# Will this change to a Trainium2 kernel pass its check?

The kernel runs 4 model parts in a row (deberta, fastc, griffin, zamba) on the 8 cores of one Trainium2 chip. It is written with Tile and Bass and kept as a source tree under src/, which a build step joins into one file. The check builds it, runs it in the instruction-level simulator with the race detector on, and compares the outputs with a reference. The source before the change passes.

## The change

~~~diff
--- a/src/common/consts.py
+++ b/src/common/consts.py
@@ -24,9 +24,10 @@
     nc.gpsimd.affine_select(out=ident, in_=ident, pattern=[[-1, 128]], compare_op=mybir.AluOpType.not_equal, fill=1.0, base=0, channel_multiplier=1).then_inc(k.pool, 1)
     for name, value in (("ones", 1.0), ("ones32", 1.0), ("half", -0.5)):
         nc.vector.memset(k[name][:], value).then_inc(k.dve, 1)
-    nc.vector.memset(k["vrows2"][:], 0.0).then_inc(k.dve, 1)
+    for name in ("vrows2", "qz"):
+        nc.vector.memset(k[name][:], 0.0).then_inc(k.dve, 1)
     nc.vector.wait_ge(k.pool, 2)
     nc.vector.tensor_copy(out=k["rev"][0:104, :], in_=k["ident"][0:104, 0:104][:, ::-1]).then_inc(k.dve, 1)
     nc.vector.tensor_scalar(out=k["twice"][:], in0=ident, scalar1=2.0, scalar2=None, op0=mybir.AluOpType.mult).then_inc(k.dve, 1)
-    return 0, 0, 6, 2
+    return 0, 0, 7, 2
 
--- a/src/common/heads.py
+++ b/src/common/heads.py
@@ -4,17 +4,16 @@
 E = 64
 N = 96
 B = 6
-def attend(k, q, heads, keys, values, qT, p, pt, neg, pos, T, between):
+def attend(k, q, heads, keys, values, qz, p, pt, neg, pos, T, between):
     nc, st = k.nc, k["stat"]
     per = heads // 2
     psum = lambda h: k.ps[h % 2][0:T, :].rearrange("p (r x) -> p r x", x=128)[:, :, 0:N]
     turned = lambda h: k.bank16(4 + h % 2)[:, 0 : B * T].rearrange("p (c t) -> p c t", t=T)
     def score(h):
-        m, at = h // 2, E * (h % 2)
-        mine = keys[h // per]
+        m, mine = h // 2, keys[h // per]
         for half in range(2):
             r = slice(4 * half, 4 * half + 4)
-            mm = nc.tensor.matmul(psum(h)[:, r, :], lhsT=qT[at : at + E, m, :], rhs=mine[at : at + E, r, m % (per // 2), :], start=True, stop=True)
+            mm = nc.tensor.matmul(psum(h)[:, r, :], lhsT=qz[:, h, :], rhs=mine[:, r, m % (per // 2), :], start=True, stop=True)
         mm.then_inc(k.scored, 1)
     def maximum(h):
         top = st[0:T, h : h + 1]
--- a/src/deberta/attention.py
+++ b/src/deberta/attention.py
@@ -14,7 +14,7 @@
         if h in (3, 6, 9):
             k.nc.vector.wait_ge(k.got[4 + h // 3], 48)
         return k[f"pos{h // 3}"][0:T, h % 3, :]
-    heads.attend(k, 0, H, pair("keys"), pair("values"), k["qT"], pair("p"), pair("pt"), pair("s"), pos, T, between)
+    heads.attend(k, 0, H, pair("keys"), pair("values"), k["qz"], pair("p"), pair("pt"), pair("s"), pos, T, between)
     for i, (lo, w) in enumerate(HALVES):
         begin_rows(k, k.bank(i)[0:T, 0:w], k["x16"][0:T, lo : lo + w], k["row_bo"][:, lo : lo + w], k["ident"])
     n = heads.scale(k, counts[-1], 0, H, 1, k["mix"], T)
--- a/src/deberta/plan.py
+++ b/src/deberta/plan.py
@@ -1,5 +1,5 @@
 from src.common.arena import BF, F32, GA, GB, LAST, WORK
-from src.deberta.config import C, D, FF, OWN, T
+from src.deberta.config import C, D, FF, H, OWN, T
 def place(k):
     k.place_all(GA, [*[(f"keys{i}", (128, 8, C // 2, OWN), BF) for i in range(2)], *[(f"values{i}", (128, C, D // 2), BF) for i in range(2)]])
     k.place_all(GB, [(f"pos{j}", (128, 3, D), BF) for j in range(4)] + [(n, (1, D), BF) for n in ("row_bo", "row_bdown", "row_gm", "row_bm")])
@@ -12,7 +12,7 @@
     ("xT", (128, C, T), BF),
     *[(f"keys_own{i}", (128, C // 2, OWN), BF) for i in range(2)],
     *[(f"values_own{i}", (128, D // 2), BF) for i in range(2)],
-    ("qT", (128, C, T), BF),
+    ("qz", (128, H, T), BF),
     ("s0", (128, D), F32),
     ("s1", (128, D), F32),
     ("p0", (128, D), BF),
@@ -27,7 +27,7 @@
     ("wide_bm", (128, D), F32),
     ("hidT", (128, FF // 128, T), BF),
 ]
-MAIN = "x16 qT s0 s1 p0 p1 pt0 pt1 mix mixT norm x1T wide_gm wide_bm row_gm row_bm row_bo row_bdown hidT keys0 keys1 values0 values1 pos0 pos1 pos2 pos3 y0"
+MAIN = "x16 qz s0 s1 p0 p1 pt0 pt1 mix mixT norm x1T wide_gm wide_bm row_gm row_bm row_bo row_bdown hidT keys0 keys1 values0 values1 pos0 pos1 pos2 pos3 y0"
 def loads(ins):
     w = lambda n: ins["deberta_w_" + n]
     out = [[("", 0, D, w(n)[:, :])] for n in ("k", "q", "v", "o")]
--- a/src/deberta/qkv.py
+++ b/src/deberta/qkv.py
@@ -48,14 +48,17 @@
         bias = k["cols0"][:, m].unsqueeze(2).to_broadcast([128, 3, OWN])
         nc.vector.wait_ge(k.pe, p + 1 + at)
         nc.vector.tensor_tensor(out=k[f"keys_own{half}"][:], in0=ps, in1=bias, op=ALU.add).then_inc(k.dve, 1)
-        done[(k.dve, v + 3 + 2 * half)] = [k[f"keys_own{half}"][:]]
+        done[(k.dve, v + 3 + 3 * half)] = [k[f"keys_own{half}"][:]]
         half_ready(k, WQ, half)
         ps = by_feature(k, ws.view(FIRST + WQ, C, D), half, 0, T, 4 + half)
         bias = b8[:, m].unsqueeze(2).to_broadcast([128, 3, T])
         nc.vector.wait_ge(k.pe, p + 3 + 2 * half)
         nc.vector.wait_ge(k.dve, v + 2)
-        nc.vector.scalar_tensor_tensor(out=k["qT"][:, m, :], in0=ps[:, :, ::-1], scalar=0.125, in1=bias, op0=ALU.mult, op1=ALU.add).then_inc(k.dve, 1)
-    return p + 5, a, v + 6, g
+        for odd in range(2):
+            rows, first = slice(64 * odd, 64 * odd + 64), 6 * half + odd
+            out = k["qz"][rows, first : first + 5 : 2, :]
+            nc.vector.scalar_tensor_tensor(out=out, in0=ps[rows, :, ::-1], scalar=0.125, in1=bias[rows], op0=ALU.mult, op1=ALU.add).then_inc(k.dve, 1)
+    return p + 5, a, v + 8, g
 def values(k, n, ws, done):
     p, a, v, g = n
     nc, w = k.nc, ws.view(FIRST + WV, C, D)
--- a/src/deberta/sections.py
+++ b/src/deberta/sections.py
@@ -26,7 +26,7 @@
         n = qkv.turn_x(k, n)
         n = qkv.keys_queries(k, n, ws, done)
         n = qkv.values(k, n, ws, done)
-        close(k, done, n, "ident twice rev ones ones32 half cols0 stat x16 xT qT vrows vrows2 w0 w1 w2 banks0 banks1 banks2 banks3")
+        close(k, done, n, "ident twice rev ones ones32 half cols0 stat x16 xT qz vrows vrows2 w0 w1 w2 banks0 banks1 banks2 banks3")
     for half in range(2):
         gather(k, k[f"keys{half}"][:], k[f"keys_own{half}"][:], "R p m t -> S p R m t")
     for half in range(2):
--- a/src/fastc/attention.py
+++ b/src/fastc/attention.py
@@ -11,7 +11,7 @@
             counts.append(heads.scale(k, counts[-1], BEFORE, H, 0, k["fmix"], T))
         if h == 6:
             counts.append(heads.turn_back(k, counts[-1], H, 0, k["fmix"], k["fmixT"], k["ident"], bias, T))
-    heads.attend(k, BEFORE, H, pair("f_keys"), pair("f_values"), k["f_qT"], pair("f_p"), pair("f_pt"), None, None, T, between)
+    heads.attend(k, BEFORE, H, pair("f_keys"), pair("f_values"), k["f_qz"], pair("f_p"), pair("f_pt"), None, None, T, between)
     norm.begin_rows(k, k.bank(0)[0:T, :], k["fx"][0:T, :], row(k, "b_o"), k["ident"])
     n = norm.spread(k, counts[-1], k["wide_g"][0:T, :], row(k, "g_out"), 2)
     n = norm.spread(k, n, k["wide_b"][0:T, :], row(k, "b_out"), 3)
--- a/src/fastc/plan.py
+++ b/src/fastc/plan.py
@@ -16,7 +16,7 @@
     ("fraw", (128, 2, C, T), BF),
     ("ft1", (128, C, T), F32),
     ("ft2", (128, C, T), F32),
-    ("f_qT", (128, C, T), BF),
+    ("f_qz", (128, 2 * C, T), BF),
     ("f_keys_own", (128, C, OWN), BF),
     ("f_values_own", (128, D), BF),
     ("fu", (128, C, T), BF),
@@ -32,8 +32,8 @@
     ("f_pt1", (128, BLOCKS, T), BF),
 ]
 PREPARED = "vrows1 fropein frope4 cols1 rope rot"
-FIRST_PART = "y0 fx fnorm fhT fhid fraw ft1 ft2 f_qT f_diag f_rows cols1 rope rot"
-ATTENTION = "fx f_qT fmix fmixT wide_g wide_b f_p0 f_p1 f_pt0 f_pt1 f_keys0 f_keys1 f_values0 f_values1 f_rows cols1"
+FIRST_PART = "y0 fx fnorm fhT fhid fraw ft1 ft2 f_qz f_diag f_rows cols1 rope rot"
+ATTENTION = "fx f_qz fmix fmixT wide_g wide_b f_p0 f_p1 f_pt0 f_pt1 f_keys0 f_keys1 f_values0 f_values1 f_rows cols1"
 REST = "fx ftmp fnorm fhT fhid fu fu2 fsig wide_g wide_b y1 f_diag f_rows edge cols1"
 def row(k, name):
     i = ROWS.index(name)
--- a/src/fastc/qkv.py
+++ b/src/fastc/qkv.py
@@ -8,7 +8,7 @@
             mm = k.nc.tensor.matmul(ps[:, m, :], lhsT=w[:, c, m * 128 : m * 128 + 128], rhs=k["fhT"][:, c, :], start=c == 0, stop=c == C - 1)
     mm.then_inc(k.pe, 1)
     return ps
-def rotate(k, i, ps, out, lo, width, projected, rotated, v):
+def rotate(k, i, ps, outs, lo, width, projected, rotated, v):
     nc = k.nc
     at = COLS["b_q" if i == 0 else "b_k"]
     raw, rot = k["fraw"][:, i, :, :], k.bank(1)[:, 0 : C * T].rearrange("p (m t) -> p m t", t=T)
@@ -25,7 +25,9 @@
     nc.vector.wait_ge(k.pe, rotated)
     nc.vector.tensor_tensor(out=t2, in0=rot[:, :, lo : lo + width], in1=table(1), op=ALU.mult).then_inc(k.dve, 1)
     nc.vector.wait_ge(k.dve, v + 3)
-    nc.vector.tensor_tensor(out=out, in0=t1, in1=t2, op=ALU.add).then_inc(k.dve, 1)
+    for row, out in outs:
+        rows = slice(row, row + out.shape[0])
+        nc.vector.tensor_tensor(out=out, in0=t1[rows], in1=t2[rows], op=ALU.add).then_inc(k.dve, 1)
 def qkv(k, n, ws, done):
     p, a, v, g = n
     nc, wq, w = k.nc, ws.view(FIRST + QK, 2 * C, D), ws.view(FIRST + VO, 2 * C, D)
@@ -38,10 +40,10 @@
     mm.then_inc(k.pe, 1)
     nc.scalar.wait_ge(k.pe, p + 2)
     nc.scalar.copy(out=k["f_values_own"][0:OWN, :], in_=ps).then_inc(k.act, 1)
-    rotate(k, 1, keys, k["f_keys_own"][:], EDGE, OWN, p + 1, p + 3, v)
+    rotate(k, 1, keys, [(0, k["f_keys_own"][:])], EDGE, OWN, p + 1, p + 3, v)
     queries = project(k, wq[:, 0:C, :], 3)
-    rotate(k, 0, queries, k["f_qT"][:], 0, T, p + 4, p + 5, v + 4)
+    rotate(k, 0, queries, [(64 * i, k["f_qz"][64 * i : 64 * i + 64, i::2, :]) for i in range(2)], 0, T, p + 4, p + 5, v + 4)
     done[(k.dve, v + 4)] = [k["f_keys_own"][:]]
     done[(k.act, a + 1)] = [k["f_values_own"][:]]
-    return p + 5, a + 1, v + 8, g
+    return p + 5, a + 1, v + 9, g
 
--- a/src/fastc/sections.py
+++ b/src/fastc/sections.py
@@ -11,7 +11,8 @@
 def run(k, ws, past_deberta):
     nc = k.nc
     with section(k, "f_first") as done:
-        n = ffn.first_norm(k, (0, 0, 0, 0))
+        nc.gpsimd.memset(k["f_qz"][:], 0.0).then_inc(k.pool, 1)
+        n = ffn.first_norm(k, (0, 0, 0, 1))
         n = ffn.half_step(k, n, 24, ws, "f1", F1UP, F1DOWN, k["y0"])
         n = load.diagonals(k, n)
         n = ffn.normed(k, n, 6, True, "a")
--- a/src/zamba/inproj.py
+++ b/src/zamba/inproj.py
@@ -59,14 +59,14 @@
         mm = nc.tensor.matmul(ps, lhsT=k["z_diag"][:, TAPS * (4 + i) + j, :], rhs=k["z_up"][:, 4 + i, j : j + N], start=j == 0, stop=j == TAPS - 1)
     mm.then_inc(k.pe, 1)
     return ps
-def convolve_values(k, i):
-    nc, ps = k.nc, k.bank(4 + i)
-    for c in range(H):
+def convolve_values(k, h):
+    nc, ps = k.nc, k.bank(4 + h % 2)[:, 0:N]
+    for i in range(2):
         for j in range(TAPS):
-            lhsT = k["z_up"][:, c, 128 * i + j : 128 * i + j + 128]
-            mm = nc.tensor.matmul(ps[:, c * 128 : c * 128 + 128], lhsT=lhsT, rhs=k["z_diag"][:, TAPS * c + j, :], start=j == 0, stop=j == TAPS - 1)
+            lhsT = k["z_up"][:, h, 128 * i + j : 128 * i + j + 128]
+            mm = nc.tensor.matmul(ps[:, i * 128 : i * 128 + 128], lhsT=lhsT, rhs=k["z_diag"][:, TAPS * h + j, :], start=j == 0, stop=j == TAPS - 1)
     mm.then_inc(k.pe, 1)
-    return ps
+    return ps.rearrange("p (i e) -> p i e", i=2)
 def silu(k, out, src):
     k.nc.scalar.activation(out=out, in_=src, func=ACT.Silu).then_inc(k.act, 1)
 
--- a/src/zamba/order.py
+++ b/src/zamba/order.py
@@ -1,8 +1,8 @@
 from concourse import mybir
 from src.zamba import inproj, ssd
-from src.zamba.config import H
+from src.zamba.config import E, H
 ACT = mybir.ActivationFunctionType
-GAP, WEIGHT = (15, 17, 22, 27), (20, 25, 29, 31)
+GAP, WEIGHT, GATED = (15, 17, 22, 27), (20, 25, 29, 31), (33, 35, 36, 37)
 def run(k, ws, done):
     nc = k.nc
     pe, act, dve = (lambda e, c: e.wait_ge(k.pe, c)), (lambda e, c: e.wait_ge(k.act, c)), (lambda e, c: e.wait_ge(k.dve, c))
@@ -73,30 +73,42 @@
     weight(2)
     weight(3)
     ACTE.preload_act_table(ACT.Silu)
-    for i in range(2):
-        ps = inproj.convolve_values(k, i)
-        pe(ACTE, 19 + i)
-        inproj.silu(k, k["z_val"][:, i, :], ps)
+    def values(h, ready):
+        ps = inproj.convolve_values(k, h)
+        pe(ACTE, ready)
+        inproj.silu(k, k["z_val"][:, :, h * E : h * E + E], ps)
+    def gate_out(i, ready):
+        dve(ACTE, ready)
+        inproj.silu(k, k["z_gate"][:, i, :], k["z_tmp"][:, i, :])
+    def mix(h, values_at, free, ready, gate_at):
+        act(PE, values_at)
+        dve(PE, free)
+        ssd.mix(k, h)
+        pe(DVE, ready)
+        act(DVE, gate_at)
+        ssd.gated(k, h)
+    values(0, 19)
+    values(1, 20)
+    gate_out(0, 18)
+    gate_out(1, 23)
     dve(PE, 23)
     gate(2, 0, 21)
-    gate(3, 1, 22)
-    for i, ready in enumerate((18, 23, 32, 33)):
-        dve(ACTE, ready)
-        inproj.silu(k, k["z_gate"][:, i, :], k["z_tmp"][:, i, :])
-    act(PE, 17)
+    mix(0, 16, WEIGHT[0], 22, 18)
+    values(2, 23)
+    gate(3, 1, 24)
+    gate_out(2, 32)
+    mix(1, 17, WEIGHT[1], 25, 19)
+    values(3, 26)
+    gate_out(3, 34)
+    mix(2, 20, 33, 27, 21)
+    mix(3, 22, 35, 28, 23)
     for h in range(H):
-        dve(PE, max(WEIGHT[h], 32 + h if h >= 2 else 0))
-        ssd.mix(k, h)
-    for h in range(H):
-        pe(DVE, 23 + h)
-        act(DVE, 18 + h)
-        ssd.gated(k, h)
-        dve(ACTE, 34 + h)
+        dve(ACTE, GATED[h])
         ACTE.activation(out=k["z_sq"][:, h, :], in_=k[f"z_own{h}"][:], func=ACT.Square).then_inc(k.act, 1)
-        done[(k.dve, 34 + h)] = [k[f"z_own{h}"][:]]
-    act(PE, 25)
+        done[(k.dve, GATED[h])] = [k[f"z_own{h}"][:]]
+    act(PE, 27)
     col = ssd.own_squares(k)
-    pe(DVE, 27)
+    pe(DVE, 29)
     DVE.tensor_copy(out=k["z_ssown"][:], in_=col).then_inc(k.dve, 1)
-    return 27, 25, 38, 1
+    return 29, 27, 38, 1
 
~~~

## Review

The diff reorders the tail of run in src/zamba/order.py, splits convolve_values per head, and rewrites semaphore counts by hand. This look, starting from that hunk, asks which instruction raises k.pe, k.act and k.dve to each count that the new waits name, and which banks the earlier steps use.

~~~text
$ cat -n src/zamba/order.py | sed -n '1,80p'
1	from concourse import mybir
2	from src.zamba import inproj, ssd
3	from src.zamba.config import H
4	ACT = mybir.ActivationFunctionType
5	GAP, WEIGHT = (15, 17, 22, 27), (20, 25, 29, 31)
6	def run(k, ws, done):
7	    nc = k.nc
8	    pe, act, dve = (lambda e, c: e.wait_ge(k.pe, c)), (lambda e, c: e.wait_ge(k.act, c)), (lambda e, c: e.wait_ge(k.dve, c))
9	    PE, ACTE, DVE = nc.tensor, nc.scalar, nc.vector
10	    nc.gpsimd.memset(k["z_up"][:, :, 0:3], 0.0).then_inc(k.pool, 1)
11	    inproj.squares(k, (0, 0, 0, 0))
12	    tile = lambda m, bank: inproj.tile(k, ws, m, bank)
13	    put, get = tile(0, 0), tile(1, 1)
14	    inproj.scales(k, 2, 4)
15	    val0, val1 = tile(2, 2), tile(3, 3)
16	    act(DVE, 7)
17	    for m, (ps, ready) in enumerate(((put, 1), (get, 2), (val0, 4), (val1, 5))):
18	        inproj.into_conv(k, m, ps, ready)
19	    act(DVE, 8)
20	    inproj.time_steps(k, 4, 6)
21	    ACTE.preload_act_table(ACT.Softplus)
22	    dve(ACTE, 6)
23	    steps = k["z_s"][:, 8:16]
24	    ACTE.activation(out=steps, in_=steps, func=ACT.Softplus).then_inc(k.act, 1)
25	    ACTE.preload_act_table(ACT.Silu)
26	    PE.wait_ge(k.pool, 1)
27	    for i, name in enumerate(("z_put", "z_get")):
28	        dve(PE, 1 + i)
29	        ps = inproj.convolve_keys(k, i)
30	        pe(ACTE, 7 + i)
31	        inproj.silu(k, k[name][:], ps)
32	    for i in range(2):
33	        inproj.into_conv(k, 4 + i, tile(4 + i, i), 9 + i)
34	    act(DVE, 9)
35	    ssd.steps(k)
36	    act(PE, 11)
37	    ssd.links(k)
38	    pe(DVE, 11)
39	    ssd.keep_links(k)
40	    dve(PE, 10)
41	    ssd.run_columns(k)
42	    pe(DVE, 12)
43	    DVE.tensor_copy(out=k["z_s"][:, 24:32], in_=k.bank(7)[:, 0 : 2 * H]).then_inc(k.dve, 1)
44	    ACTE.preload_act_table(ACT.Exp)
45	    def gap(h, ready):
46	        pe(DVE, ready)
47	        if h >= 2:
48	            dve(DVE, WEIGHT[h - 2])
49	        ssd.gap(k, h)
50	        dve(ACTE, GAP[h])
51	        ssd.fade(k, h)
52	    def gate(i, bank, ready):
53	        inproj.scaled(k, k["z_tmp"][:, i, :], tile(6 + i, bank), ready)
54	    def weight(h):
55	        act(DVE, 12 + h)
56	        ssd.weight(k, h)
57	    ssd.run(k, 0)
58	    ssd.run(k, 1)
59	    dve(DVE, 13)
60	    gap(0, 13)
61	    gap(1, 14)
62	    dve(PE, 8)
63	    gate(0, 0, 15)
64	    dve(PE, GAP[0])
65	    ssd.run(k, 2)
66	    weight(0)
67	    gap(2, 16)
68	    gate(1, 1, 17)
69	    dve(PE, GAP[1])
70	    ssd.run(k, 3)
71	    weight(1)
72	    gap(3, 18)
73	    weight(2)
74	    weight(3)
75	    ACTE.preload_act_table(ACT.Silu)
76	    for i in range(2):
77	        ps = inproj.convolve_values(k, i)
78	        pe(ACTE, 19 + i)
79	        inproj.silu(k, k["z_val"][:, i, :], ps)
80	    dve(PE, 23)
~~~

Order.py shows the call order and the counts waited on, but not the increments inside ssd and inproj calls. This look, following the calls ssd.mix, ssd.gated, ssd.gap, ssd.weight and ssd.run in order.py, asks how many increments each makes, which banks and tiles each touches, and which waits each holds.

~~~text
$ cat -n src/zamba/ssd.py | sed -n '1,80p'
1	from concourse import mybir
2	from src.zamba.config import E, H, N
3	ALU = mybir.AluOpType
4	ACT = mybir.ActivationFunctionType
5	PARTS = ((0, N), (N, 128))
6	def steps(k):
7	    s = k["z_s"]
8	    for i in range(2):
9	        h = slice(H * i, H * i + H)
10	        k.nc.vector.tensor_tensor(out=s[:, 16:24][:, h], in0=s[:, 8:16][:, h], in1=k["z_headf"][:, 1, :], op=ALU.mult).then_inc(k.dve, 1)
11	def links(k):
12	    nc, link = k.nc, k.bank(6)[:, 0:384]
13	    nc.tensor.matmul(link[:, 0:N], lhsT=k["z_put"][:, 0:128], rhs=k["z_get"][:], start=True, stop=True)
14	    nc.tensor.matmul(link[:, N:384], lhsT=k["z_put"][:, 128:256], rhs=k["z_get"][:, 128:256], start=True, stop=True).then_inc(k.pe, 1)
15	def keep_links(k):
16	    for lo, width in PARTS:
17	        f = slice(lo, lo + width)
18	        k.nc.vector.tensor_tensor(out=k["z_link"][:, f], in0=k.bank(6)[:, f], in1=k["z_tri"][:, 0, 0:width], op=ALU.mult).then_inc(k.dve, 1)
19	def run_columns(k):
20	    nc, s, tri, run = k.nc, k["z_s"], k["z_tri"], k.bank(7)[:, 0 : 2 * H]
21	    nc.tensor.matmul(run[:, 0:H], lhsT=tri[:, 0, 0:128], rhs=s[:, 16 : 16 + H], start=True, stop=True)
22	    for i in range(2):
23	        mm = nc.tensor.matmul(run[:, H : 2 * H], lhsT=tri[:, i, 128:256], rhs=s[:, 16 + H * i : 16 + H * i + H], start=i == 0, stop=i == 1)
24	    mm.then_inc(k.pe, 1)
25	def run(k, h):
26	    nc, s = k.nc, k["z_s"]
27	    for i in range(2):
28	        da = s[:, 16 + H * i + h : 17 + H * i + h].to_broadcast([128, 128])
29	        mm = nc.tensor.matmul(k.bank(2 + h % 2)[:, 0:N], lhsT=da, rhs=k["z_tri"][:, i, :], start=i == 0, stop=i == 1)
30	    mm.then_inc(k.pe, 1)
31	def gap(k, h):
32	    for i, (lo, width) in enumerate(PARTS):
33	        at = k["z_s"][:, 24 + H * i + h : 25 + H * i + h]
34	        out, src = k["z_fade"][:, h % 2, lo : lo + width], k.bank(2 + h % 2)[:, N - width : N]
35	        k.nc.vector.tensor_scalar(out=out, in0=src, scalar1=at, scalar2=0.0, op0=ALU.subtract, op1=ALU.min).then_inc(k.dve, 1)
36	def fade(k, h):
37	    f = k["z_fade"][:, h % 2, :]
38	    k.nc.scalar.activation(out=f, in_=f, func=ACT.Exp).then_inc(k.act, 1)
39	def weight(k, h):
40	    for i, (lo, width) in enumerate(PARTS):
41	        dt, f = k["z_s"][:, 8 + H * i + h : 9 + H * i + h], slice(lo, lo + width)
42	        k.nc.vector.scalar_tensor_tensor(out=k["z_m"][:, h, f], in0=k["z_fade"][:, h % 2, f], scalar=dt, in1=k["z_link"][:, f], op0=ALU.mult, op1=ALU.mult).then_inc(k.dve, 1)
43	def mix(k, h):
44	    nc, out, m, skip = k.nc, k.bank(6 + h % 2)[:, 0:N], k["z_m"][:, h, :], k["z_skip"][:, h, :]
45	    val = lambda i: k["z_val"][:, i, h * E : h * E + E]
46	    nc.tensor.matmul(out, lhsT=val(0), rhs=m[:, 0:N], start=True, stop=False)
47	    nc.tensor.matmul(out[:, 0:128], lhsT=val(0), rhs=skip, start=False, stop=False)
48	    nc.tensor.matmul(out[:, 128:256], lhsT=val(1), rhs=m[:, N:384], start=False, stop=False)
49	    nc.tensor.matmul(out[:, 128:256], lhsT=val(1), rhs=skip, start=False, stop=True).then_inc(k.pe, 1)
50	def gated(k, h):
51	    k.nc.vector.tensor_tensor(out=k[f"z_own{h}"][:], in0=k.bank(6 + h % 2)[:, 0:N], in1=k["z_gate"][:, h, :], op=ALU.mult).then_inc(k.dve, 1)
52	def own_squares(k):
53	    col = k.bank(4)[:, 0:2]
54	    for i in range(2):
55	        for h in range(H):
56	            mm = k.nc.tensor.matmul(col[:, i : i + 1], lhsT=k["z_sq"][:, h, 128 * i : 128 * i + 128], rhs=k["ones"][:, 0:1], start=h == 0, stop=h == H - 1)
57	    mm.then_inc(k.pe, 1)
58	    return col
~~~

In ssd.py, gap and weight make two k.dve increments each, run, mix and own_squares one k.pe each, fade one k.act, and mix writes bank 6 + h % 2. This look, from the calls inproj.tile, into_conv, scaled and convolve_values in order.py, asks what increments and banks inproj.py adds.

~~~text
$ cat -n src/zamba/inproj.py | sed -n '1,75p'
1	from concourse import mybir
2	from src.zamba.config import CH, F, FIRST, H, N, TAPS, TILES, WPG, WU, WZ
3	ALU = mybir.AluOpType
4	ACT = mybir.ActivationFunctionType
5	def tile(k, ws, m, bank):
6	    nc, ps = k.nc, k.bank(bank)[:, 0:N]
7	    for c in range(8):
8	        if m < 2:
9	            lhsT = ws.view(FIRST + WPG, 32, 128)[:, 16 * m + c, :]
10	        else:
11	            lhsT = ws.view(FIRST + (WU if m < TILES else WZ), 8, CH)[:, c, (m - 2) % 4 * 128 : (m - 2) % 4 * 128 + 128]
12	        mm = nc.tensor.matmul(ps, lhsT=lhsT, rhs=k["z_x"][:, c, :], start=c == 0, stop=c == 7)
13	    mm.then_inc(k.pe, 1)
14	    return ps
15	def squares(k, n):
16	    for i in range(4):
17	        f = slice(2 * i, 2 * i + 2)
18	        k.nc.scalar.activation(out=k["z_sq"][:, f, :], in_=k["z_x"][:, f, :], func=ACT.Square).then_inc(k.act, 1)
19	    return n[0], n[1] + 4, n[2], n[3]
20	def scales(k, p, a):
21	    nc, s, ps = k.nc, k["z_s"], k.bank(7)
22	    total, col = ps[:, 0:N], ps[:, N : N + 2]
23	    for c in range(8):
24	        if c % 2 == 0:
25	            nc.tensor.wait_ge(k.act, a - 3 + c // 2)
26	        nc.tensor.matmul(total, lhsT=k["ones"][:], rhs=k["z_sq"][:, c, :], start=c == 0, stop=c == 7)
27	    for i in range(2):
28	        for c in range(8):
29	            mm = nc.tensor.matmul(col[:, i : i + 1], lhsT=k["z_sq"][:, c, 128 * i : 128 * i + 128], rhs=k["ones"][:, 0:1], start=c == 0, stop=c == 7)
30	    mm.then_inc(k.pe, 1)
31	    eps = k["z_eps"][:, 0:1]
32	    nc.scalar.wait_ge(k.pe, p + 1)
33	    for out, src in ((k["z_rs"][:], total), (s[:, 0:2], col)):
34	        nc.scalar.activation(out=out, in_=src, func=ACT.Ln, scale=1.0 / F, bias=eps).then_inc(k.act, 1)
35	    for i, out in enumerate((k["z_rs"][:], s[:, 0:2])):
36	        nc.scalar.wait_ge(k.act, a + 1 + i)
37	        nc.scalar.activation(out=out, in_=out, func=ACT.Exp, scale=-0.5).then_inc(k.act, 1)
38	def scaled(k, out, ps, ready):
39	    k.nc.vector.wait_ge(k.pe, ready)
40	    k.nc.vector.tensor_tensor(out=out, in0=ps, in1=k["z_rs"][:], op=ALU.mult).then_inc(k.dve, 1)
41	def into_conv(k, m, ps, ready):
42	    at = (m + 4) % TILES
43	    scaled(k, k["z_up"][:, at, 3 : N + 3], ps, ready)
44	def time_steps(k, v, ready):
45	    nc, s = k.nc, k["z_s"]
46	    dt = k.bank(6)[:, 0 : 2 * H].rearrange("p (i h) -> p i h", h=H)
47	    for i in range(2):
48	        for c in range(8):
49	            mm = nc.tensor.matmul(dt[:, i, :], lhsT=k["z_x"][:, c, 128 * i : 128 * i + 128], rhs=k["z_wdt"][:, c, :], start=c == 0, stop=c == 7)
50	    mm.then_inc(k.pe, 1)
51	    nc.vector.wait_ge(k.pe, ready)
52	    for i in range(2):
53	        nc.vector.scalar_tensor_tensor(
54	            out=s[:, 8 + H * i : 8 + H * i + H], in0=dt[:, i, :], scalar=s[:, i : i + 1], in1=k["z_headf"][:, 0, :], op0=ALU.mult, op1=ALU.add
55	        ).then_inc(k.dve, 1)
56	def convolve_keys(k, i):
57	    nc, ps = k.nc, k.bank(4 + i)[:, 0:N]
58	    for j in range(TAPS):
59	        mm = nc.tensor.matmul(ps, lhsT=k["z_diag"][:, TAPS * (4 + i) + j, :], rhs=k["z_up"][:, 4 + i, j : j + N], start=j == 0, stop=j == TAPS - 1)
60	    mm.then_inc(k.pe, 1)
61	    return ps
62	def convolve_values(k, i):
63	    nc, ps = k.nc, k.bank(4 + i)
64	    for c in range(H):
65	        for j in range(TAPS):
66	            lhsT = k["z_up"][:, c, 128 * i + j : 128 * i + j + 128]
67	            mm = nc.tensor.matmul(ps[:, c * 128 : c * 128 + 128], lhsT=lhsT, rhs=k["z_diag"][:, TAPS * c + j, :], start=j == 0, stop=j == TAPS - 1)
68	    mm.then_inc(k.pe, 1)
69	    return ps
70	def silu(k, out, src):
71	    k.nc.scalar.activation(out=out, in_=src, func=ACT.Silu).then_inc(k.act, 1)
~~~

Counting from order.py, ssd.py and inproj.py, the k.pe, k.act and k.dve counts named in the reordered zamba tail match their increments, and bank reuse there is waited for. Next, from the diff's hunk in src/deberta/qkv.py: which waits compare with k.dve counts inside keys_queries and by_feature, now that a half adds three increments?

~~~text
$ cat -n src/deberta/qkv.py | sed -n '1,80p'
1	from concourse import mybir
2	from src.deberta.config import C, D, EDGE, FIRST, OWN, T, WK, WQ, WV
3	ALU = mybir.AluOpType
4	VECTORS = 54
5	def turn_x(k, n):
6	    p, a, v, g = n
7	    nc, ps = k.nc, k.bank16(7)[:, 0 : C * T]
8	    nc.tensor.wait_ge(k.pool, g)
9	    nc.tensor.wait_ge(k.got[0], 48)
10	    for c in range(C):
11	        mm = nc.tensor.transpose(ps[:, c * T : c * T + T], k["x16"][0:T, c * 128 : c * 128 + 128], k["ident"][0:T, 0:T])
12	    mm.then_inc(k.pe, 1)
13	    nc.vector.wait_ge(k.pe, p + 1)
14	    nc.vector.tensor_copy(out=k["xT"][:], in_=ps.rearrange("p (c t) -> p c t", t=T)).then_inc(k.dve, 1)
15	    return p + 1, a, v + 1, g
16	def turn_vectors(k, p):
17	    nc, cols = k.nc, k.bank16(6)[:, 0:VECTORS]
18	    nc.tensor.wait_ge(k.got[1], 96)
19	    nc.tensor.transpose(cols, k["vrows"][0:VECTORS, :], k["ident"][0:VECTORS, 0:VECTORS]).then_inc(k.pe, 1)
20	    nc.vector.wait_ge(k.pe, p + 1)
21	    nc.vector.tensor_copy(out=k["cols0"][:, 0:VECTORS], in_=cols).then_inc(k.dve, 1)
22	def by_feature(k, w, half, lo, n, bank):
23	    ps = k.bank(bank)[:, 0 : 3 * n].rearrange("p (m t) -> p m t", t=n)
24	    for m in range(3):
25	        for c in range(C):
26	            f = (3 * half + m) * 128
27	            mm = k.nc.tensor.matmul(ps[:, m, :], lhsT=w[:, c, f : f + 128], rhs=k["xT"][:, c, lo : lo + n], start=c == 0, stop=c == C - 1)
28	    mm.then_inc(k.pe, 1)
29	    return ps
30	def half_ready(k, load, half):
31	    k.nc.tensor.wait_ge(k.got[8 + 2 * load + half], 16)
32	def load(k, ws, load, half, src):
33	    f = slice(384 * half, 384 * half + 384)
34	    dst = ws.view(FIRST + load, C, D)[:, :, f]
35	    k.nc.sync.dma_start(out=dst, in_=src[:, f].rearrange("(c p) n -> p c n", p=128)).then_inc(k.got[8 + 2 * load + half], 16)
36	def keys_queries(k, n, ws, done):
37	    p, a, v, g = n
38	    nc, b8 = k.nc, k["stat"][:, 56:62]
39	    nc.tensor.wait_ge(k.dve, v)
40	    for half in range(2):
41	        m, at = slice(3 * half, 3 * half + 3), 3 * half
42	        half_ready(k, WK, half)
43	        ps = by_feature(k, ws.view(FIRST + WK, C, D), half, EDGE, OWN, half)
44	        if half == 0:
45	            turn_vectors(k, p + 1)
46	            nc.vector.wait_ge(k.dve, v + 1)
47	            nc.vector.tensor_scalar(out=b8, in0=k["cols0"][:, 6:12], scalar1=0.125, scalar2=None, op0=ALU.mult).then_inc(k.dve, 1)
48	        bias = k["cols0"][:, m].unsqueeze(2).to_broadcast([128, 3, OWN])
49	        nc.vector.wait_ge(k.pe, p + 1 + at)
50	        nc.vector.tensor_tensor(out=k[f"keys_own{half}"][:], in0=ps, in1=bias, op=ALU.add).then_inc(k.dve, 1)
51	        done[(k.dve, v + 3 + 2 * half)] = [k[f"keys_own{half}"][:]]
52	        half_ready(k, WQ, half)
53	        ps = by_feature(k, ws.view(FIRST + WQ, C, D), half, 0, T, 4 + half)
54	        bias = b8[:, m].unsqueeze(2).to_broadcast([128, 3, T])
55	        nc.vector.wait_ge(k.pe, p + 3 + 2 * half)
56	        nc.vector.wait_ge(k.dve, v + 2)
57	        nc.vector.scalar_tensor_tensor(out=k["qT"][:, m, :], in0=ps[:, :, ::-1], scalar=0.125, in1=bias, op0=ALU.mult, op1=ALU.add).then_inc(k.dve, 1)
58	    return p + 5, a, v + 6, g
59	def values(k, n, ws, done):
60	    p, a, v, g = n
61	    nc, w = k.nc, ws.view(FIRST + WV, C, D)
62	    for half in range(2):
63	        f, ps = slice(384 * half, 384 * half + 384), k.bank(2 + half)[0:OWN, 0:384]
64	        half_ready(k, WV, half)
65	        for c in range(C):
66	            mm = nc.tensor.matmul(ps, lhsT=k["xT"][:, c, EDGE : EDGE + OWN], rhs=w[:, c, f], start=c == 0, stop=c == C - 1)
67	        mm.then_inc(k.pe, 1)
68	        nc.scalar.wait_ge(k.pe, p + 1 + half)
69	        nc.scalar.copy(out=k[f"values_own{half}"][0:OWN, :], in_=ps).then_inc(k.act, 1)
70	        done[(k.act, a + 1 + half)] = [k[f"values_own{half}"][:]]
71	    return p + 2, a + 2, v, g
~~~

In keys_queries of deberta/qkv.py, PE waits for k.dve at v before the loop over the halves, the k.dve waits inside the loop use v + 1 and v + 2, and the qz write waits for v + 2, above the memset's count if the section starts with consts. From the diff's hunk in src/deberta/sections.py: who waits on counts of consts, and what closes and holds qz?

~~~text
$ cat -n src/deberta/sections.py | sed -n '1,70p'
1	from src.common.consts import build_consts
2	from src.common.exchange import gather, signal
3	from src.common.section import close, section
4	from src.common.vectors import load_rows
5	from src.deberta import attention, ffn, load, plan, qkv
6	from src.fastc import load as f_load
7	from src.fastc import plan as f_plan
8	from src.griffin import load as g_load
9	from src.zamba import load as z_load
10	def run(k, ws):
11	    nc, loads = k.nc, plan.loads(k.ins)
12	    with section(k, "d_keys") as done:
13	        w = [k.ins["deberta_w_" + name] for name in "kqv"]
14	        for half in range(2):
15	            for i in range(2):
16	                qkv.load(k, ws, i, half, w[i])
17	        k.pid_act, k.pid_sp = nc.scalar.partition_id(), nc.sync.partition_id()
18	        load.load_rows(k, done)
19	        qkv.load(k, ws, 2, 0, w[2])
20	        nc.sync.wait_ge(k.pe, 5)
21	        load.load_bias(k, 0)
22	        done[(k.got[4], 48)] = [k["pos0"][:]]
23	        qkv.load(k, ws, 2, 1, w[2])
24	        f_load.load_small(k, done)
25	        n = build_consts(k)
26	        n = qkv.turn_x(k, n)
27	        n = qkv.keys_queries(k, n, ws, done)
28	        n = qkv.values(k, n, ws, done)
29	        close(k, done, n, "ident twice rev ones ones32 half cols0 stat x16 xT qT vrows vrows2 w0 w1 w2 banks0 banks1 banks2 banks3")
30	    for half in range(2):
31	        gather(k, k[f"keys{half}"][:], k[f"keys_own{half}"][:], "R p m t -> S p R m t")
32	    for half in range(2):
33	        gather(k, k[f"values{half}"][:], k[f"values_own{half}"][0:96, :], "R (c i) f -> S (R i) c f", c=6)
34	    with section(k, "d_main") as done:
35	        nc.sync.wait_ge(k.scored, 1)
36	        for j in range(1, 4):
37	            load.load_bias(k, j)
38	        for i in range(3, 12):
39	            ws.load(i, loads[i], done)
40	        n = attention.attend(k, (0, 0, 0, 0))
41	        n = ffn.project(k, n, ws)
42	        f_plan.load_behind_deberta(k, ws, done, n)
43	        load_rows(k, k["vrows2"], g_load.rows(k) + z_load.rows(k), k.got[3])
44	        z_load.load_small(k, k.got[3])
45	        done[(k.got[3], 16 * 27)] = [k[name][:] for name in ("vrows2", "z_wdt", "z_heads")]
46	        n = ffn.normed(k, n)
47	        n = f_load.turn_small(k, n)
48	        n = ffn.ffn(k, n, ws)
49	        close(k, done, n, plan.MAIN + " " + f_plan.PREPARED + " ident rev ones half cols0 stat banks0 banks1 banks2 banks3")
50	    return signal(k, [k[name] for name in "pos0 pos1 pos2 pos3 row_bo row_bdown row_gm row_bm".split()])
~~~

Sections.py shows consts runs first on vector work in d_keys, a sync wait on k.pe at 5 that the change leaves alone, and qz closed in d_keys; PE's wait in keys_queries follows. From the grown qz in the diff's src/deberta/plan.py: how are WORK tiles packed, and what does the new size displace or run into?

~~~text
$ cat -n src/common/arena.py | sed -n '1,80p'
1	from concourse import mybir
2	BF = mybir.dt.bfloat16
3	F32 = mybir.dt.float32
4	U8 = mybir.dt.uint8
5	SLOT = 9216
6	SLOTS = 12
7	RING = 0
8	CONST = RING + SLOT * SLOTS
9	GA = CONST + 4096
10	GB = GA + 24576
11	WORK = GB + 24576
12	LAST = WORK + 41312
13	END = WORK + 48896
14	class Kit:
15	    def __init__(self, tc, ins, outs, stack):
16	        self.tc, self.nc, self.ins, self.outs = tc, tc.nc, ins, outs
17	        self.base = -(-self.nc.sbuf_base // 32) * 32
18	        stack.enter_context(self.nc.sbuf_tensor("arena", [128, END], U8))
19	        self.ps = [self.nc.alloc_psum_tensor(f"banks{i}", [128, 1024], F32) for i in range(4)]
20	        self.t = {f"banks{i}": ps for i, ps in enumerate(self.ps)}
21	        self.pe, self.act, self.dve, self.pool = (tc.alloc_semaphore("count_" + n) for n in ("pe", "act", "dve", "pool"))
22	        for name in ("scored", "topped", "exped", "turned", "copied0", "copied1", "mixed", "upped", "acted"):
23	            setattr(self, name, tc.alloc_semaphore(name))
24	        self.got = [tc.alloc_semaphore(f"got{i}") for i in range(14)]
25	    def place(self, name, shape, dtype, offset):
26	        size = 4 if dtype == F32 else 2
27	        width = size
28	        for n in shape[1:]:
29	            width *= n
30	        assert offset % 32 == 0 and offset + width <= END, (name, offset, width)
31	        self.t[name] = self.nc.alloc_sbuf_tensor_at(name, list(shape), dtype, offset=self.base + offset)
32	        return self.t[name]
33	    def place_all(self, start, table):
34	        for name, shape, dtype in table:
35	            self.place(name, shape, dtype, start)
36	            width = 4 if dtype == F32 else 2
37	            for n in shape[1:]:
38	                width *= n
39	            start += -(-width // 32) * 32
40	        return start
41	    def __getitem__(self, name):
42	        return self.t[name]
43	    def bank(self, i):
44	        return self.ps[i // 2][:, (i % 2) * 512 : (i % 2) * 512 + 512]
45	    def bank16(self, i):
46	        return self.bank(i).bitcast(BF)
~~~

arena.py places tiles by hand-set offsets: WORK runs to LAST, 41312 bytes, and to END, 48896, with one assert at END. From the diff's src/deberta/plan.py, which calls place_all: which tables start at WORK and LAST, and do the tiles after the enlarged qz now reach bytes of tiles placed elsewhere?

~~~text
$ cat -n src/deberta/plan.py | sed -n '1,45p'
1	from src.common.arena import BF, F32, GA, GB, LAST, WORK
2	from src.deberta.config import C, D, FF, OWN, T
3	def place(k):
4	    k.place_all(GA, [*[(f"keys{i}", (128, 8, C // 2, OWN), BF) for i in range(2)], *[(f"values{i}", (128, C, D // 2), BF) for i in range(2)]])
5	    k.place_all(GB, [(f"pos{j}", (128, 3, D), BF) for j in range(4)] + [(n, (1, D), BF) for n in ("row_bo", "row_bdown", "row_gm", "row_bm")])
6	    k.place_all(LAST, [("stat", (128, 64), F32), ("y0", (128, D), BF), ("vrows", (128, 128), BF), ("vrows1", (128, 128), BF), ("vrows2", (128, 128), BF)])
7	    end = k.place_all(WORK, OWN_TENSORS)
8	    assert end <= LAST, end - WORK
9	    return end
10	OWN_TENSORS = [
11	    ("x16", (128, D), BF),
12	    ("xT", (128, C, T), BF),
13	    *[(f"keys_own{i}", (128, C // 2, OWN), BF) for i in range(2)],
14	    *[(f"values_own{i}", (128, D // 2), BF) for i in range(2)],
15	    ("qT", (128, C, T), BF),
16	    ("s0", (128, D), F32),
17	    ("s1", (128, D), F32),
18	    ("p0", (128, D), BF),
19	    ("p1", (128, D), BF),
20	    ("pt0", (128, C, T), BF),
21	    ("pt1", (128, C, T), BF),
22	    ("mix", (128, D), BF),
23	    ("mixT", (128, C, T), BF),
24	    ("norm", (128, D), BF),
25	    ("x1T", (128, C, T), BF),
26	    ("wide_gm", (128, D), F32),
27	    ("wide_bm", (128, D), F32),
28	    ("hidT", (128, FF // 128, T), BF),
29	]
30	MAIN = "x16 qT s0 s1 p0 p1 pt0 pt1 mix mixT norm x1T wide_gm wide_bm row_gm row_bm row_bo row_bdown hidT keys0 keys1 values0 values1 pos0 pos1 pos2 pos3 y0"
31	def loads(ins):
32	    w = lambda n: ins["deberta_w_" + n]
33	    out = [[("", 0, D, w(n)[:, :])] for n in ("k", "q", "v", "o")]
34	    out += [[("", 0, D, w("up")[:, D * j : D * j + D])] for j in range(4)]
35	    out += [[("", 0, D, w("down")[D * j : D * j + D, :])] for j in range(4)]
36	    return out
37	def columns(ins):
38	    v = lambda n: ins["deberta_" + n]
39	    return {"b_k": (0, v("b_k")), "b_q": (6, v("b_q")), "b_v": (12, v("b_v")), "g_a": (18, v("g_a")), "b_a": (24, v("b_a")), "b_up": (30, v("b_up"))}
~~~

The deberta plan places OWN_TENSORS at WORK, asserts end <= LAST and hands end on; qz adds C * T * 2 bytes, so later tiles shift. From these lines and the diff's pool memset: which other code places tiles from that end, what are T, OWN and EDGE, and who increments or waits on k.pool?

~~~text
$ grep -rnE 'k\.pool|place\(|place_all\(|assert |^[A-Z, ]*\b(EDGE|OWN|T|D|FF|E)\b[A-Z, ]* = |return .*\bg \+|, g \+ 1' src
src/griffin/handover.py:5:EDGE, T = 4, 104
src/griffin/handover.py:22:    nc.gpsimd.tensor_tensor(out=st[0:T, 2:3], in0=st[0:T, 1:2], in1=k["half"][0:T, 0:1], op=ALU.pow).then_inc(k.pool, 1)
src/griffin/handover.py:23:    nc.vector.wait_ge(k.pool, g + 1)
src/griffin/handover.py:34:    return p + 2, a + 3, v + 3, g + 1
src/griffin/config.py:3:D = 1024
src/griffin/config.py:9:FF = 384
src/griffin/inproj.py:11:        k.nc.gpsimd.memset(k[name][:, 0:3], 0.0).then_inc(k.pool, 1)
src/griffin/inproj.py:12:    k.nc.tensor.wait_ge(k.pool, g + 2)
src/griffin/inproj.py:14:    return p, a, v, g + 2
src/griffin/plan.py:3:def place(k):
src/griffin/plan.py:5:    k.place_all(GA, [("g_h", (128, 8, 4, PART), BF), *branches("s", 0), *branches("s", 1), ("g_x1", (128, 8, PART), BF)])
src/griffin/plan.py:6:    k.place_all(GB, [*branches("u", 0), *branches("u", 1)])
src/griffin/plan.py:7:    k.place_all(GB, [t for i in range(2) for t in ((f"g_x2{i}", (128, 8, M), BF), (f"g_ss8{i}", (8, M), F32))])
src/griffin/plan.py:8:    k.place_all(GB + 10240, [(f"g_hid0{m}", (128, 8, M), BF) for m in range(3)])
src/griffin/plan.py:9:    k.place_all(GA, [(f"g_hid1{m}", (128, 8, M), BF) for m in range(3)])
src/griffin/plan.py:10:    top = k.place_all(WORK + 34304, [("g_diaga", (128, TAPS, A), BF), ("g_diagb", (128, TAPS, B), BF), ("g_hs", (128, 4, PART), BF), ("g_xs", (128, 8, PART), BF), ("g_c", (128, 16), F32)])
src/griffin/plan.py:11:    assert top <= LAST, top - WORK
src/griffin/plan.py:12:    end = k.place_all(WORK, OWN_TENSORS)
src/griffin/plan.py:13:    assert end <= WORK + 31744, end - WORK
src/griffin/plan.py:14:    k.place_all(WORK, MLP_TENSORS)
src/griffin/plan.py:15:    k.place("g_x2T1", (128, M), F32, LAST + 2560)
src/griffin/plan.py:16:    k.place_all(LAST - 2048, [t for i in range(2) for t in ((f"y2T{i}", (128, M), BF), (f"y2rows{i}", (128, 2, 128), BF))])
src/deberta/config.py:1:D = 768
src/deberta/config.py:3:E = 64
src/deberta/config.py:4:OWN = 96
src/deberta/config.py:5:EDGE = 4
src/deberta/config.py:6:T = OWN + 2 * EDGE
src/deberta/config.py:8:FF = 3072
src/deberta/plan.py:3:def place(k):
src/deberta/plan.py:4:    k.place_all(GA, [*[(f"keys{i}", (128, 8, C // 2, OWN), BF) for i in range(2)], *[(f"values{i}", (128, C, D // 2), BF) for i in range(2)]])
src/deberta/plan.py:5:    k.place_all(GB, [(f"pos{j}", (128, 3, D), BF) for j in range(4)] + [(n, (1, D), BF) for n in ("row_bo", "row_bdown", "row_gm", "row_bm")])
src/deberta/plan.py:6:    k.place_all(LAST, [("stat", (128, 64), F32), ("y0", (128, D), BF), ("vrows", (128, 128), BF), ("vrows1", (128, 128), BF), ("vrows2", (128, 128), BF)])
src/deberta/plan.py:7:    end = k.place_all(WORK, OWN_TENSORS)
src/deberta/plan.py:8:    assert end <= LAST, end - WORK
src/deberta/qkv.py:8:    nc.tensor.wait_ge(k.pool, g)
src/schedule.py:20:    d_plan.place(k)
src/schedule.py:21:    f_plan.place(k)
src/schedule.py:22:    g_plan.place(k)
src/schedule.py:23:    z_plan.place(k)
src/common/norm.py:8:    T = out.shape[0]
(104 lines in all)
~~~

T is 104 and OWN 96; the grep was cut at 40 of 104 lines, so this output shows no k.pool user outside griffin and deberta, nor fastc's placing, reached from schedule.py:21. The next file from the diff, src/fastc/plan.py, asks where f_qz and PREPARED lie and whether the larger tables collide with live tiles.

~~~text
$ cat -n src/fastc/plan.py | sed -n '1,60p'
1	from src.common.arena import BF, F32, GB, LAST, WORK
2	from src.fastc.config import BLOCKS, C, D, FF, FIRST, OWN, ROWS, T, TAPS
3	def place(k):
4	    k.place_all(LAST + 2560, [("rope", (128, 4, T), F32), ("rot", (128, 128), BF), ("fropein", (128, 2, 32), BF), ("frope4", (128, 2, 4, 32), BF)])
5	    k.place("f_rows", (128, 2, D), BF, LAST + 5248)
6	    k.place_all(GB, [*[(f"f_keys{i}", (128, 8, C // 2, OWN), BF) for i in range(2)], *[(f"f_values{i}", (128, BLOCKS, D // 2), BF) for i in range(2)], ("f_diag", (128, TAPS * C, 128), BF)])
7	    k.place("y1", (128, D), BF, LAST + 5248)
8	    end = k.place_all(WORK, OWN_TENSORS)
9	    assert end <= LAST, end - WORK
10	OWN_TENSORS = [
11	    ("fx", (128, D), BF),
12	    ("ftmp", (128, D), F32),
13	    ("fnorm", (128, D), BF),
14	    ("fhT", (128, C, T), BF),
15	    ("fhid", (128, FF // 128, T), BF),
16	    ("fraw", (128, 2, C, T), BF),
17	    ("ft1", (128, C, T), F32),
18	    ("ft2", (128, C, T), F32),
19	    ("f_qT", (128, C, T), BF),
20	    ("f_keys_own", (128, C, OWN), BF),
21	    ("f_values_own", (128, D), BF),
22	    ("fu", (128, C, T), BF),
23	    ("fu2", (128, C, T), BF),
24	    ("fsig", (128, C, T), F32),
25	    ("fmix", (128, D), BF),
26	    ("fmixT", (128, C, T), BF),
27	    ("wide_g", (128, D), F32),
28	    ("wide_b", (128, D), F32),
29	    ("f_p0", (128, 768), BF),
30	    ("f_p1", (128, 768), BF),
31	    ("f_pt0", (128, BLOCKS, T), BF),
32	    ("f_pt1", (128, BLOCKS, T), BF),
33	]
34	PREPARED = "vrows1 fropein frope4 cols1 rope rot"
35	FIRST_PART = "y0 fx fnorm fhT fhid fraw ft1 ft2 f_qT f_diag f_rows cols1 rope rot"
36	ATTENTION = "fx f_qT fmix fmixT wide_g wide_b f_p0 f_p1 f_pt0 f_pt1 f_keys0 f_keys1 f_values0 f_values1 f_rows cols1"
37	REST = "fx ftmp fnorm fhT fhid fu fu2 fsig wide_g wide_b y1 f_diag f_rows edge cols1"
38	def row(k, name):
39	    i = ROWS.index(name)
40	    at = 32 * (i % 3)
41	    return k["f_rows"][at : at + 1, i // 3, :]
42	def loads(ins):
43	    w = lambda n: ins["fastc_w_" + n]
44	    n = C * D
45	    out = [[("", 0, 1024, w("f1up")[:, 1024 * j : 1024 * j + 1024])] for j in range(2)]
46	    out += [[("", 0, D, w("f1down")[1024 * j : 1024 * j + 1024, :])] for j in range(2)]
47	    out += [[("", 0, D, w("q")[:, :]), ("", n, D, w("k")[:, :])], [("", 0, D, w("v")[:, :]), ("", n, D, w("o")[:, :])]]
48	    out += [[("", 0, 1024, w("pw1")[:, :])], [("", 0, D, w("pw2")[:, :])]]
49	    out += [[("", 0, 1024, w("f2up")[:, 1024 * j : 1024 * j + 1024])] for j in range(2)]
50	    out += [[("", 0, D, w("f2down")[1024 * j : 1024 * j + 1024, :])] for j in range(2)]
51	    return out
52	def load_behind_deberta(k, ws, done, n):
53	    nc, parts = k.nc, loads(k.ins)
54	    for i in range(3):
55	        ws.load(FIRST + i, parts[i], done)
56	    nc.sync.wait_ge(k.pe, n[0])
57	    ws.load(FIRST + 3, parts[3], done, 16)
58	    for j in range(2):
59	        nc.sync.wait_ge(k.upped, 6 * j + 6)
60	        ws.load(FIRST + 4 + j, parts[4 + j], done, 16)
~~~

With T 104, the deberta table ends at WORK + 36384 (was 35136), under LAST at WORK + 41312; fastc's OWN_TENSORS start at WORK too. Sections.py:44 loads z_wdt and z_heads during d_main, perhaps inside that space. From there: where are these placed, and who uses k.pool in every folder?

~~~text
$ grep -rnE 'k\.pool|"z_wdt"|"z_heads"|WORK[ ,]|LAST \+' src
src/griffin/handover.py:22:    nc.gpsimd.tensor_tensor(out=st[0:T, 2:3], in0=st[0:T, 1:2], in1=k["half"][0:T, 0:1], op=ALU.pow).then_inc(k.pool, 1)
src/griffin/handover.py:23:    nc.vector.wait_ge(k.pool, g + 1)
src/griffin/inproj.py:11:        k.nc.gpsimd.memset(k[name][:, 0:3], 0.0).then_inc(k.pool, 1)
src/griffin/inproj.py:12:    k.nc.tensor.wait_ge(k.pool, g + 2)
src/griffin/plan.py:10:    top = k.place_all(WORK + 34304, [("g_diaga", (128, TAPS, A), BF), ("g_diagb", (128, TAPS, B), BF), ("g_hs", (128, 4, PART), BF), ("g_xs", (128, 8, PART), BF), ("g_c", (128, 16), F32)])
src/griffin/plan.py:12:    end = k.place_all(WORK, OWN_TENSORS)
src/griffin/plan.py:13:    assert end <= WORK + 31744, end - WORK
src/griffin/plan.py:14:    k.place_all(WORK, MLP_TENSORS)
src/griffin/plan.py:15:    k.place("g_x2T1", (128, M), F32, LAST + 2560)
src/deberta/sections.py:45:        done[(k.got[3], 16 * 27)] = [k[name][:] for name in ("vrows2", "z_wdt", "z_heads")]
src/deberta/plan.py:7:    end = k.place_all(WORK, OWN_TENSORS)
src/deberta/qkv.py:8:    nc.tensor.wait_ge(k.pool, g)
src/common/norm.py:30:    nc.gpsimd.tensor_tensor(out=s[0:rows, 15:16], in0=s[0:rows, 14:15], in1=k["half"][0:rows, 0:1], op=ALU.pow).then_inc(k.pool, 1)
src/common/norm.py:35:    nc.vector.wait_ge(k.pool, g)
src/common/norm.py:73:    nc.vector.wait_ge(k.pool, g)
src/common/section.py:9:    for sem, count in zip((k.pe, k.act, k.dve, k.pool), n):
src/common/arena.py:11:WORK = GB + 24576
src/common/arena.py:12:LAST = WORK + 41312
src/common/arena.py:13:END = WORK + 48896
src/common/consts.py:22:    nc.gpsimd.memset(ident, 0.0).then_inc(k.pool, 1)
src/common/consts.py:23:    nc.gpsimd.wait_ge(k.pool, 1)
src/common/consts.py:24:    nc.gpsimd.affine_select(out=ident, in_=ident, pattern=[[-1, 128]], compare_op=mybir.AluOpType.not_equal, fill=1.0, base=0, channel_multiplier=1).then_inc(k.pool, 1)
src/common/consts.py:28:    nc.vector.wait_ge(k.pool, 2)
src/fastc/sections.py:42:        nc.gpsimd.memset(k["fu2"][:], 0.0).then_inc(k.pool, 1)
src/fastc/plan.py:4:    k.place_all(LAST + 2560, [("rope", (128, 4, T), F32), ("rot", (128, 128), BF), ("fropein", (128, 2, 32), BF), ("frope4", (128, 2, 4, 32), BF)])
src/fastc/plan.py:5:    k.place("f_rows", (128, 2, D), BF, LAST + 5248)
src/fastc/plan.py:7:    k.place("y1", (128, D), BF, LAST + 5248)
src/fastc/plan.py:8:    end = k.place_all(WORK, OWN_TENSORS)
src/zamba/inproj.py:49:            mm = nc.tensor.matmul(dt[:, i, :], lhsT=k["z_x"][:, c, 128 * i : 128 * i + 128], rhs=k["z_wdt"][:, c, :], start=c == 0, stop=c == 7)
src/zamba/order.py:10:    nc.gpsimd.memset(k["z_up"][:, :, 0:3], 0.0).then_inc(k.pool, 1)
src/zamba/order.py:26:    PE.wait_ge(k.pool, 1)
src/zamba/plan.py:5:    k.place_all(LAST + 5248 + 2048, [("z_wdt", (128, 16, H), BF), ("z_heads", (128, 3, H), BF)])
src/zamba/plan.py:10:    k.place("z_tri", (128, 2, N), F32, WORK + 31744)
src/zamba/plan.py:11:    k.place_all(WORK + 37952, [("z_skip", (128, H, E), BF), ("z_headf", (128, 3, H), F32), ("z_eps", (128, 2), F32)])
src/zamba/plan.py:12:    end = k.place_all(WORK, OWN_TENSORS)
src/zamba/plan.py:13:    assert end <= WORK + 28736, end - WORK
src/zamba/fold.py:11:        return k["z_wdt"][:, step - 32, :], k["z_wdt"][:, step - 24, :], step - 32
src/zamba/outproj.py:11:    nc.gpsimd.tensor_tensor(out=s[:, 44:46], in0=s[:, 42:44], in1=k["half"][:, 0:2], op=ALU.pow).then_inc(k.pool, 1)
src/zamba/outproj.py:23:    nc.vector.wait_ge(k.pool, g + 1)
src/zamba/load.py:18:    load(k["z_wdt"][:], k.ins["zamba_w_dt"].rearrange("(c p) n -> p c n", p=128))
(45 lines in all)
~~~

z_wdt lies at LAST + 7296, beyond the grown tables; z_tri at WORK + 31744 and g_diaga at WORK + 34304 likely load after deberta. Pool hits show norm.py waits on g at lines 35 and 73. From those hits: does the norm under first_norm carry a starting pool count of 1 through its increment and waits?

~~~text
$ cat -n src/common/norm.py | sed -n '1,78p'
1	from concourse import mybir
2	ALU = mybir.AluOpType
3	ACT = mybir.ActivationFunctionType
4	def one_row(k, row, T):
5	    at = row.base_partition()
6	    return k["ones"][at : at + 1, 0:T]
7	def begin_rows(k, out, res, row, eye):
8	    T = out.shape[0]
9	    k.nc.tensor.matmul(out, lhsT=eye[0:T, 0:T], rhs=res, start=True, stop=False)
10	    k.nc.tensor.matmul(out, lhsT=one_row(k, row, T), rhs=row, start=False, stop=False)
11	def begin_turned(k, out, xT, row):
12	    T = out.shape[0]
13	    k.nc.tensor.matmul(out, lhsT=one_row(k, row, T), rhs=row, start=True, stop=False)
14	    for c in range(xT.shape[1]):
15	        k.nc.tensor.matmul(out[:, c * 128 : c * 128 + 128], lhsT=xT[:, c, :], rhs=k["ident"][:], start=False, stop=False)
16	def stats(k, n, parts, first):
17	    p, a, v, g = n
18	    for i, x in enumerate(parts):
19	        k.nc.vector.wait_ge(k.pe, first + i)
20	        k.nc.vector.bn_stats(out=k["stat"][0 : x.shape[0], 6 * i : 6 * i + 6], in_=x).then_inc(k.dve, 1)
21	    return p, a, v + len(parts), g
22	def deviation(k, n, parts, rows, eps):
23	    p, a, v, g = n
24	    nc, s = k.nc, k["stat"]
25	    nc.vector.wait_ge(k.dve, v)
26	    nc.vector.bn_aggr(out=s[0:rows, 12:14], in_=s[0:rows, 0 : 6 * parts]).then_inc(k.dve, 1)
27	    nc.vector.wait_ge(k.dve, v + 1)
28	    nc.vector.tensor_scalar(out=s[0:rows, 14:15], in0=s[0:rows, 13:14], scalar1=eps, scalar2=None, op0=ALU.add).then_inc(k.dve, 1)
29	    nc.gpsimd.wait_ge(k.dve, v + 2)
30	    nc.gpsimd.tensor_tensor(out=s[0:rows, 15:16], in0=s[0:rows, 14:15], in1=k["half"][0:rows, 0:1], op=ALU.pow).then_inc(k.pool, 1)
31	    return p, a, v + 2, g + 1
32	def center(k, n, norm, x, rows, width):
33	    p, a, v, g = n
34	    nc, s, half = k.nc, k["stat"], width // 256
35	    nc.vector.wait_ge(k.pool, g)
36	    for i in range(2):
37	        f = slice(128 * half * i, 128 * half * (i + 1))
38	        nc.vector.tensor_scalar(out=norm[:, f], in0=x(f), scalar1=s[0:rows, 12:13], scalar2=s[0:rows, 15:16], op0=ALU.subtract, op1=ALU.mult).then_inc(k.dve, 1)
39	        nc.tensor.wait_ge(k.dve, v + i + 1)
40	        for c in range(half):
41	            at = half * i + c
42	            mm = nc.tensor.transpose(k.bank16(4 + i)[:, c * rows : (c + 1) * rows], norm[:, at * 128 : at * 128 + 128], k["ident"][0:rows, 0:rows])
43	        mm.then_inc(k.pe, 1)
44	    return p + 2, a, v + 2, g
45	def scale_turned(k, n, out, rows, chunks, gain, bias):
46	    p, a, v, g = n
47	    nc, half = k.nc, chunks // 2
48	    nc.vector.wait_ge(k.pe, p - 1)
49	    nc.scalar.wait_ge(k.pe, p)
50	    for c in range(half):
51	        ps, at = k.bank16(4)[:, c * rows : (c + 1) * rows], c
52	        nc.vector.tensor_scalar(out=out[:, at, :], in0=ps, scalar1=gain[:, at : at + 1], scalar2=bias[:, at : at + 1], op0=ALU.mult, op1=ALU.add).then_inc(k.dve, 1)
53	        ps, at = k.bank16(5)[:, c * rows : (c + 1) * rows], half + c
54	        nc.scalar.activation(out=out[:, at, :], in_=ps, func=ACT.Identity, scale=gain[:, at : at + 1], bias=bias[:, at : at + 1]).then_inc(k.act, 1)
55	    return p, a + half, v + half, g
56	def spread(k, n, out, row, bank):
57	    p, a, v, g = n
58	    nc, T = k.nc, out.shape[0]
59	    width = row.shape[1]
60	    for lo in range(0, width, 512):
61	        w = min(512, width - lo)
62	        mm = nc.tensor.matmul(k.bank(bank + lo // 512)[0:T, 0:w], lhsT=one_row(k, row, T), rhs=row[:, lo : lo + w], start=True, stop=True)
63	    mm.then_inc(k.pe, 1)
64	    nc.scalar.wait_ge(k.pe, p + 1)
65	    nc.scalar.copy(out=out, in_=k.ps[bank // 2][0:T, bank % 2 * 512 : bank % 2 * 512 + width]).then_inc(k.act, 1)
66	    return p + 1, a + 1, v, g
67	def finish_rows(k, n, out, x, tmp, gain, bias, parts):
68	    p, a, v, g = n
69	    nc, s = k.nc, k["stat"]
70	    T = out.shape[0]
71	    for f in parts:
72	        nc.vector.scalar_tensor_tensor(out=tmp[:, f], in0=x(f), scalar=s[0:T, 12:13], in1=gain[:, f], op0=ALU.subtract, op1=ALU.mult).then_inc(k.dve, 1)
73	    nc.vector.wait_ge(k.pool, g)
74	    for i, f in enumerate(parts):
75	        nc.vector.wait_ge(k.dve, v + i + 1)
76	        nc.vector.scalar_tensor_tensor(out=out[:, f], in0=tmp[:, f], scalar=s[0:T, 15:16], in1=bias[:, f], op0=ALU.mult, op1=ALU.add).then_inc(k.dve, 1)
77	    return p, a, v + 2 * len(parts), g
~~~

Norm.py carries g through: deviation adds one pool increment, and center makes vector wait for that total, 2 from a start of 1, hence also after the memset. Last, from the diff's renames and first_norm hunk: does another line still name qT, and does first_norm pass n on?

~~~text
$ grep -rnE 'qT|first_norm|convolve_values|deviation\(|center\(|n\[3\]|clear|critical|barrier|yield|def section|def close|rotate\(|build_consts' src
src/deberta/sections.py:1:from src.common.consts import build_consts
src/deberta/sections.py:25:        n = build_consts(k)
src/deberta/sections.py:29:        close(k, done, n, "ident twice rev ones ones32 half cols0 stat x16 xT qT vrows vrows2 w0 w1 w2 banks0 banks1 banks2 banks3")
src/deberta/plan.py:15:    ("qT", (128, C, T), BF),
src/deberta/plan.py:30:MAIN = "x16 qT s0 s1 p0 p1 pt0 pt1 mix mixT norm x1T wide_gm wide_bm row_gm row_bm row_bo row_bdown hidT keys0 keys1 values0 values1 pos0 pos1 pos2 pos3 y0"
src/deberta/attention.py:17:    heads.attend(k, 0, H, pair("keys"), pair("values"), k["qT"], pair("p"), pair("pt"), pair("s"), pos, T, between)
src/deberta/ffn.py:20:    n = norm.deviation(k, n, 2, T, EPS)
src/deberta/ffn.py:21:    n = norm.center(k, n, k["norm"][0:T, :], lambda f: k.ps[0][0:T, f], T, D)
src/deberta/ffn.py:37:    n = norm.deviation(k, n, 2, T, EPS)
src/deberta/qkv.py:57:        nc.vector.scalar_tensor_tensor(out=k["qT"][:, m, :], in0=ps[:, :, ::-1], scalar=0.125, in1=bias, op0=ALU.mult, op1=ALU.add).then_inc(k.dve, 1)
src/common/norm.py:22:def deviation(k, n, parts, rows, eps):
src/common/norm.py:32:def center(k, n, norm, x, rows, width):
src/common/section.py:3:def section(k, name):
src/common/section.py:5:    with k.tc.tile_critical(name=name, done=done):
src/common/section.py:6:        yield done
src/common/section.py:7:def close(k, done, n, names):
src/common/consts.py:20:def build_consts(k):
src/common/exchange.py:8:        yield
src/common/heads.py:7:def attend(k, q, heads, keys, values, qT, p, pt, neg, pos, T, between):
src/common/heads.py:17:            mm = nc.tensor.matmul(psum(h)[:, r, :], lhsT=qT[at : at + E, m, :], rhs=mine[at : at + E, r, m % (per // 2), :], start=True, stop=True)
src/fastc/sections.py:14:        n = ffn.first_norm(k, (0, 0, 0, 0))
src/fastc/plan.py:19:    ("f_qT", (128, C, T), BF),
src/fastc/plan.py:35:FIRST_PART = "y0 fx fnorm fhT fhid fraw ft1 ft2 f_qT f_diag f_rows cols1 rope rot"
src/fastc/plan.py:36:ATTENTION = "fx f_qT fmix fmixT wide_g wide_b f_p0 f_p1 f_pt0 f_pt1 f_keys0 f_keys1 f_values0 f_values1 f_rows cols1"
src/fastc/conv.py:45:    n = norm.deviation(k, n, 1, OWN, EPS)
src/fastc/conv.py:46:    n = norm.center(k, n, k["fnorm"][0:OWN, :], lambda f: ps[:, f], OWN, D)
src/fastc/finish.py:6:    n = norm.deviation(k, n, 1, T, 4 * EPS)
src/fastc/attention.py:14:    heads.attend(k, BEFORE, H, pair("f_keys"), pair("f_values"), k["f_qT"], pair("f_p"), pair("f_pt"), None, None, T, between)
src/fastc/ffn.py:13:    n = norm.deviation(k, (p, a + 1, v + 1, g), 1, T, 4 * EPS if twice else EPS)
src/fastc/ffn.py:15:    n = norm.center(k, n, k["fnorm"][0:T, :], lambda f: ps[:, f], T, D)
src/fastc/ffn.py:18:def first_norm(k, n):
src/fastc/ffn.py:21:    n = norm.deviation(k, n, 1, T, EPS)
src/fastc/ffn.py:22:    n = norm.center(k, n, k["fnorm"][0:T, :], lambda f: x[:, f], T, D)
src/fastc/qkv.py:11:def rotate(k, i, ps, out, lo, width, projected, rotated, v):
src/fastc/qkv.py:41:    rotate(k, 1, keys, k["f_keys_own"][:], EDGE, OWN, p + 1, p + 3, v)
src/fastc/qkv.py:43:    rotate(k, 0, queries, k["f_qT"][:], 0, T, p + 4, p + 5, v + 4)
src/zamba/inproj.py:19:    return n[0], n[1] + 4, n[2], n[3]
src/zamba/inproj.py:62:def convolve_values(k, i):
src/zamba/order.py:77:        ps = inproj.convolve_values(k, i)
~~~

The grep showed the qT and f_qT uses, each of them renamed in the diff, and ffn.py lines 13 to 22 passing n on; section.py uses tile_critical, but its ordering and clearing were not shown. The zamba, deberta and norm counts close on read lines. Question for the check: do the unread section entry and fastc rotate waits hold?

## Verdict

1. Change: zamba's value convolution, gates and mixes interleave per head; query tiles become zero-padded and meet all 128 key rows.
2. Zamba counts (order.py, ssd.py, inproj.py): PE reaches 18 before the tail, then values 19, 20, gate 21, mix 22, values 23, gate 24, mix 25, values 26, mixes 27, 28, squares 29. ACT starts at 15: values 16, 17, gates 18, 19, values 20, gate 21, values 22, gate 23, squares 24-27. DVE starts at 31: 32, gated 33, 34, gated 35, 36, 37, copy 38. Waits and returned totals match; no cycle appears.
3. Banks: values(2) and values(3) refill banks 4 and 5 after PE waited ACT 16 and 17; mix(2) and mix(3) refill 6 and 7 after DVE 33 and 35; own_squares refills bank 4 after ACT 27.
4. Deberta: the qz memset precedes the v + 2 wait at qkv.py:56. After two increments for cols0 and b8, the key and query writes of each half make three, so keys land at v + 3 and v + 6, total v + 8.
5. Memory: OWN_TENSORS ends at WORK + 36384, below LAST at 41312; z_wdt lies at LAST + 7296. Fastc likely ends at WORK + 31552.
6. Fastc: the memset takes pool count 1; norm.py:30-35 carries g, so DVE waits for 2 before the f_qz writes.
7. Open: section.py's entry ordering, fastc rotate's inner waits and griffin's load times were not read; likely sound. The heaviest risk, the zamba counts, comes out correct.

Forecast: passes.

## The check

~~~text
tile_stack_deberta_fastc_griffin_zamba.py: 46 modules, 1963 lines
Relative error of output 0 in the simulator: 3.781e-03
Relative error of output 1 in the simulator: 5.708e-03
Relative error of output 2 in the simulator: 8.386e-03
Relative error of output 3 in the simulator: 9.517e-03
1 passed
~~~

## What the pass rests on

The check printed one pass, with relative errors from 3.781e-03 to 9.517e-03. The new wait for DVE count 33 before mix(2) decides when bank 6, read by gated(0), is overwritten. Does the race detector judge by semaphore order or by simulated time?

~~~text
$ grep -rnE 'RaceCondition|[Hh]appens.before|vector.clock|race detect' lib/concourse
(library or docs, not printed)
~~~

From the diff's tail in src/zamba/order.py, now in place: which lines stand between gated(0), the wait for DVE count 33 and mix(2), and could another wait there still order the reuse of bank 6 after gated(0)?

~~~text
$ cat -n src/zamba/order.py | sed -n '72,116p'
72	    gap(3, 18)
73	    weight(2)
74	    weight(3)
75	    ACTE.preload_act_table(ACT.Silu)
76	    def values(h, ready):
77	        ps = inproj.convolve_values(k, h)
78	        pe(ACTE, ready)
79	        inproj.silu(k, k["z_val"][:, :, h * E : h * E + E], ps)
80	    def gate_out(i, ready):
81	        dve(ACTE, ready)
82	        inproj.silu(k, k["z_gate"][:, i, :], k["z_tmp"][:, i, :])
83	    def mix(h, values_at, free, ready, gate_at):
84	        act(PE, values_at)
85	        dve(PE, free)
86	        ssd.mix(k, h)
87	        pe(DVE, ready)
88	        act(DVE, gate_at)
89	        ssd.gated(k, h)
90	    values(0, 19)
91	    values(1, 20)
92	    gate_out(0, 18)
93	    gate_out(1, 23)
94	    dve(PE, 23)
95	    gate(2, 0, 21)
96	    mix(0, 16, WEIGHT[0], 22, 18)
97	    values(2, 23)
98	    gate(3, 1, 24)
99	    gate_out(2, 32)
100	    mix(1, 17, WEIGHT[1], 25, 19)
101	    values(3, 26)
102	    gate_out(3, 34)
103	    mix(2, 20, 33, 27, 21)
104	    mix(3, 22, 35, 28, 23)
105	    for h in range(H):
106	        dve(ACTE, GATED[h])
107	        ACTE.activation(out=k["z_sq"][:, h, :], in_=k[f"z_own{h}"][:], func=ACT.Square).then_inc(k.act, 1)
108	        done[(k.dve, GATED[h])] = [k[f"z_own{h}"][:]]
109	    act(PE, 27)
110	    col = ssd.own_squares(k)
111	    pe(DVE, 29)
112	    DVE.tensor_copy(out=k["z_ssown"][:], in_=col).then_inc(k.dve, 1)
113	    return 29, 27, 38, 1
~~~

The cut search did not show the detector's rule. Order.py lines 96 to 103 give no PE wait besides DVE count 33 that follows gated(0) before mix(2). Does lowering that count to WEIGHT[2], which is 29, make the detector report bank 6?

Line 103 of src/zamba/order.py holds PE at DVE count 33, which is gated(0), before mix(2) overwrites bank 6. Both heads use bank 6 + h % 2, so the old contents are still to be read. With count 29, the weights of head 2 remain ordered, but PE's other waits there, ACT 17, DVE 25 and ACT 20, do not include gated(0). The read by vector and the write by PE should then be unordered, a data race in PSUM even if simulated timing keeps the values right.

~~~diff
--- a/src/zamba/order.py
+++ b/src/zamba/order.py
@@ -100,7 +100,7 @@
     mix(1, 17, WEIGHT[1], 25, 19)
     values(3, 26)
     gate_out(3, 34)
-    mix(2, 20, 33, 27, 21)
+    mix(2, 20, WEIGHT[2], 27, 21)
     mix(3, 22, 35, 28, 23)
     for h in range(H):
         dve(ACTE, GATED[h])
~~~

Data race: the build should go through and the simulator's detector should raise RaceCondition on banks3, between the tensor engine's write in ssd.mix for head 2 and the vector engine's read in ssd.gated for head 0.

~~~text
tile_stack_deberta_fastc_griffin_zamba.py: 46 modules, 1963 lines
E   concourse.bass_interp.WorkerRaceCondition: Worker process crashed during simulation: 1 (exit code 1), 2 (exit code 1), 3 (exit code 1), 4 (exit code 1), 5 (exit code 1), 6 (exit code 1), 7 (exit code 1), 8 (exit code 1)
E   Worker 1 raised bass_rust.PsumBankConflict: PSUM bank conflict (core 0): PE WRITE(banks3) and the earlier DVE READ(banks3) both use PSUM bank 6, partitions 0-31, and nothing orders them: the earlier instruction is DVE instruction #403 and engine PE is only synchronized with DVE instructions through #399. Two engines may not access one 2048-byte PSUM bank within the same 32-partition quadrant at the same time, reads included and whether or not their bytes overlap (here partitions 0-127 on DVE and 0-127 on PE): the bank is one single-ported RAM per partition and the hardware does not arbitrate. On trn2 the NEFF runs to completion and NRT reports TRAINIUM_NC_ERROR_TYPE_PSUM_COLLISION (NRT_EXEC_COMPLETED_WITH_ERR, code 1004), a colliding read can return corrupted data and a colliding Activation or DVE write is mostly dropped; measured for every pairing of a PE write, an Activation read or write and a DVE read or write in one block, clean across quadrants and across banks. Order the two with a semaphore wait, or put them on different banks. (neuron-cc's scheduler fences such pairs, in
E   Prior Instruction I-3332 : DVE TensorTensor wait:S[count_act]>=130 out=[dt.bfloat16@timed_kernel/z_own0_281_set:[[256, 128], [1, 256]]] in=[dt.float32@banks3_set:[[1024, 128], [1, 256]], dt.bfloat16@timed_kernel/z_gate_273_set:[[1024, 128], [1, 256]]] op=AluOpType.mult  update:S[count_dve]++1 layer=timed_kernel
E   Current Instruction I-3378 :  PE Matmult wait:S[count_dve]>=357 out=[dt.float32@banks3_set:[[1024, 128], [1, 256]]] in=[dt.bfloat16@timed_kernel/z_m_290_set+768:[[1536, 128], [1, 256]], dt.bfloat16@timed_kernel/z_val_276_set+256:[[1024, 128], [1, 128]]] start_tensor_calc=True stop_tensor_calc=False tile_size=(128, 128) tile_position=(0, 0)  layer=timed_kernel
E   Prior READ AP: PhysicalAccessPattern(ap=[[1024, 128], [1, 256]], offset=0, dtype=dt.float32, dynamic_ap_info=None, memref='banks3', memsetref='banks3_set', shape_register=None, bass_ap=None)
E   Current WRITE AP: PhysicalAccessPattern(ap=[[1024, 128], [1, 256]], offset=0, dtype=dt.float32, dynamic_ap_info=None, memref='banks3', memsetref='banks3_set', shape_register=None, bass_ap=None)
E   Prior Instruction Traceback:
E     File "test_sim_stack_deberta_fastc_griffin_zamba.py", line 1161, in test_tile_stack_deberta_fastc_griffin_zamba
E       _rtest()
E     File "test_sim_stack_deberta_fastc_griffin_zamba.py", line 867, in test_tile_stack_deberta_fastc_griffin_zamba
E       _ret = tile_stack_deberta_fastc_griffin_zamba_kernel(tc, ins, outs)
E     File "src/main.py:11, in tile_stack_deberta_fastc_griffin_zamba_kernel
E       schedule__run(tc, ins, outs, stack)
E     File "src/schedule.py:28, in schedule__run
E       zamba_sections__run(k, ws, griffin_sections__run(k, ws))
E     File "src/zamba/sections.py:13, in zamba_sections__run
E       n = zamba_order__run(k, ws, done)
E     File "src/zamba/order.py:96, in zamba_order__run
E       mix(0, 16, zamba_order__WEIGHT[0], 22, 18)
E     File "src/zamba/order.py:89, in mix
E       zamba_ssd__gated(k, h)
E     File "src/zamba/ssd.py:51, in zamba_ssd__gated
E       k.nc.vector.tensor_tensor(out=k[f"z_own{h}"][:], in0=k.bank(6 + h % 2)[:, 0:zamba_config__N], in1=k["z_gate"][:, h, :], op=zamba_ssd__ALU.mult).then_inc(k.dve, 1)
E   Current Instruction Traceback:
E     File "test_sim_stack_deberta_fastc_griffin_zamba.py", line 1161, in test_tile_stack_deberta_fastc_griffin_zamba
E       _rtest()
E     File "test_sim_stack_deberta_fastc_griffin_zamba.py", line 867, in test_tile_stack_deberta_fastc_griffin_zamba
E       _ret = tile_stack_deberta_fastc_griffin_zamba_kernel(tc, ins, outs)
E     File "src/main.py:11, in tile_stack_deberta_fastc_griffin_zamba_kernel
E       schedule__run(tc, ins, outs, stack)
E     File "src/schedule.py:28, in schedule__run
E       zamba_sections__run(k, ws, griffin_sections__run(k, ws))
E     File "src/zamba/sections.py:13, in zamba_sections__run
E       n = zamba_order__run(k, ws, done)
E     File "src/zamba/order.py:103, in zamba_order__run
E       mix(2, 20, zamba_order__WEIGHT[2], 27, 21)
E     File "src/zamba/order.py:86, in mix
E       zamba_ssd__mix(k, h)
E     File "src/zamba/ssd.py:46, in zamba_ssd__mix
E       nc.tensor.matmul(out, lhsT=val(0), rhs=m[:, 0:zamba_config__N], start=True, stop=False)
E   (The other workers' errors are in this exception's `raised`, and on stderr.)
1 failed
~~~

## Why

In src/zamba/order.py, the changed kernel passed with PE waiting for k.dve count 33 before head 2's mix. Count 33 is gated(0), the vector read of bank 6, and bank 6 + h % 2 in ssd.py sends head 2's mix into that same bank. With the count lowered to 29 as the single edit, the run failed: PsumBankConflict named mix(2)'s write and gated(0)'s read on bank 6, with PE synchronized with DVE only through instruction #399 and the read at #403. This isolates that wait alone; no run broke the qz and f_qz memsets, the shifted tiles or the other new counts. To carry away: the reuse of bank 6 held where PE's wait before head 2's mix reached gated(0)'s count, 34 before the change and 33 after, and failed at 29 in the changed kernel.

Read before the verdict: src/zamba/order.py:1-80, src/zamba/ssd.py:1-80, src/zamba/inproj.py:1-75, src/deberta/qkv.py:1-80, src/deberta/sections.py:1-70, src/common/arena.py:1-80, src/deberta/plan.py:1-45, src/fastc/plan.py:1-60, src/common/norm.py:1-78.
